# Will this change to a Trainium2 kernel pass its check?

The kernel runs 3 model parts in a row (loftr, wavlm, wan) on the 8 cores of one Trainium2 chip. It is written with Tile and Bass and kept as a source tree under src/, which a build step joins into one file. The check builds it, runs it in the instruction-level simulator with the race detector on, and compares the outputs with a reference. The source before the change passes.

## The change

~~~diff
--- a/src/common/attend.py
+++ b/src/common/attend.py
@@ -1,13 +1,14 @@
 from concourse import mybir
 from src.common import softmax
 BF16 = mybir.dt.bfloat16
-def weights(h, k, *, score, banks, p, pT, neg, total, turn_banks):
+def weights(h, k, *, score, banks, p, pT, neg, total, turn_banks, fill):
     nc, pe, act, dve = h.nc, h.pe, h.act, h.dve
     scored = []
     for b, bank in enumerate(banks):
         for i in range(2):
             ins = score(2 * b + i, bank[:, i * 256 : (i + 1) * 256])
         scored.append(pe.up(ins))
+    fill(3)
     done = {}
     exps = {}
     def maxima(b):
@@ -29,6 +30,8 @@
         view = bank[:, 0:384].bitcast(BF16)
         for i in range(3):
             pair = part * 3 + i
+            if pair in (2, 4):
+                fill(1)
             pe.wait(dve, ready[pair // 2])
             for rt in range(2):
                 at = (i * 2 + rt) * 128
--- a/src/schedule.py
+++ b/src/schedule.py
@@ -82,17 +82,16 @@
     wavlm.feed_forward(h, k, w)
     x.scatter(*((flat(w[f"w_parts{c}"]), flat(w[f"w_part{c}"])) for c in range(2)))
     y0.send(x, l["l_ynat"], w["w_parts1"][:, :, :, :])
-    wan.modulation(h, k, n, 1)
-    x.gather((n["n_modg1"][:, :].rearrange("p (r c) -> p r c", r=8), n["n_msend1"][:, :]))
     wan.rope_tables(h, k, n)
-    wan.keep_warm(h, k, 14)
+    wan.keep_warm(h, k, 8)
     with s.block(h, "stream_cq1", gate=w["w_parts1"]):
         wan_loads.square(s, n, ins, "cq", range(1, 2))
     wavlm.finish(h, k, w)
     wan.input_norm(h, k, n, w)
     x.gather((flat(n["n_ng"]), flat3(n["n_wn"])))
-    wan.spread_rest(h, n)
-    wan.keep_warm(h, k, 20)
+    wan.modulation(h, k, n, 1)
+    x.gather((n["n_modg1"][:, :].rearrange("p (r c) -> p r c", r=8), n["n_msend1"][:, :]))
+    wan.keep_warm(h, k, 10)
     with s.block(h, "stream_cq3", gate=n["n_ng"]):
         wan_loads.square(s, n, ins, "cq", range(2, 4))
         wan_loads.square(s, n, ins, "o", range(0, 2))
@@ -109,6 +108,7 @@
     wan.self_attention(h, k, n)
     x.scatter((flat(n["n_recv"]), flat(n["n_send"])))
     wan.keep_warm(h, k, 14)
+    wan.spread_rest(h, n)
     wan.zeros(h, n)
     wavlm.rows_out(h, k, w)
     with s.block(h, "stream_last", gate=n["n_recv"]):
--- a/src/wan/tokens.py
+++ b/src/wan/tokens.py
@@ -34,6 +34,7 @@
         h, banks=h.bank[2:4], w=quarters(t, "o"), x=mix, bias=t["n_bias"][:, 0, :], pick=k["pick64"],
         ready=[lambda: pe.wait(dve, mixB), lambda: None])
     pe.holds(*(t[f"n_wo{q}"] for q in range(4)), t["n_recv"], at=done[1])
+    filler(h, k, h.bank[5])(3)
     x2 = gated(h, t, banks=h.bank[2:4], done=done, gate=GATE1, base=lambda b: y, out="n_x2")
     counts = []
     for b in range(2):
@@ -56,6 +57,7 @@
             kk = 6 * b + i
             ins = nc.tensor.matmul(total, lhsT=k["ones"][:, :], rhs=t["n_sq"][:, kk, :], start=kk == 0, stop=kk == KT - 1)
     act.wait(pe, pe.up(ins))
+    filler(h, k, h.bank[0])(4)
     scale = norms.rsqrt(h, t["n_rs"][:, :], total, 1.0 / D, EPS, factor=math.log(SCALE))
     dve.wait(act, scale)
     rs = t["n_rs"][:, :].unsqueeze(1).unsqueeze(1).to_broadcast([128, 3, 2, N])
@@ -75,7 +77,8 @@
             )
         return ins
     done = attend.weights(
-        h, k, score=score, banks=h.bank[0:3], p=t["n_p2"], pT=t["n_pT2"], neg=t["n_neg"], total=t["n_tot"], turn_banks=h.bank[3:5]
+        h, k, score=score, banks=h.bank[0:3], p=t["n_p2"], pT=t["n_pT2"], neg=t["n_neg"], total=t["n_tot"], turn_banks=h.bank[3:5],
+        fill=filler(h, k, h.bank[7]),
     )
     for part in range(2):
         bank = h.bank[part]
--- a/src/wavlm/attend.py
+++ b/src/wavlm/attend.py
@@ -1,5 +1,6 @@
 from concourse import mybir
 from src.common import attend
+from src.common.warm import filler
 from src.wavlm.config import N
 BF16 = mybir.dt.bfloat16
 def window_attention(h, k, t):
@@ -12,6 +13,7 @@
         )
     done = attend.weights(
         h, k, score=score, banks=h.bank[0:3], p=t["w_p"], pT=t["w_pT"], neg=t["w_neg"], total=t["w_sum"], turn_banks=h.bank[3:5],
+        fill=filler(h, k, h.bank[7]),
     )
     for part in range(2):
         bank = h.bank[part]
--- a/src/wavlm/layer.py
+++ b/src/wavlm/layer.py
@@ -24,7 +24,7 @@
 def attention(h, k, t):
     with h.section("wavlm_attend"):
         attend.window_attention(h, k, t)
-        h.pe.holds(*_names(t, "kg", "qbd", "pos", "p", "vn", "pT"), k["ident"], k["flip"], *h.bank[0:5])
+        h.pe.holds(*_names(t, "kg", "qbd", "pos", "p", "vn", "pT"), k["ident"], k["flip"], *h.bank[0:5], h.bank[7])
         h.act.holds(*_names(t, "p", "pT", "neg", "sum", "mixT"), *h.bank[0:5])
         h.dve.holds(*_names(t, "p", "pT", "neg", "sum", "mixT"), *h.bank[0:5])
 def close_attention(h, k, t, src, view):
~~~

## Review

The diff moves wan.modulation, wan.spread_rest and a gather in src/schedule.py and adds filler matmuls on banks 7, 5 and 0. This look reads the body of src/schedule.py to answer: what stands between the old and new places of modulation and spread_rest, and which tiles and blocks are declared around them?

~~~text
$ cat -n src/schedule.py | sed -n '50,129p'
50	    wan.mem_columns(h, k, n)
51	    with s.block(h, "stream_wavlm", gate=l["l_pab"], small=[s.late, s.bias]):
52	        loftr_front.later_loads(s, l, ins, ("mup", "mdown"))
53	        wavlm_loads.bias_loads(s.bias, nc.sync, w, ins)
54	        wavlm_loads.loads(s, w, ins, ("k", "v", "q"))
55	        wavlm_loads.small_loads(h, s.late, nc.sync, k, w, ins)
56	        wan_loads.vector_rows(h, s.late, nc.sync, k["rows2"], ins)
57	    loftr.closing(h, k, l, n)
58	    loftr.feed_forward(h, k, l)
59	    wavlm.project(h, s, k, w, l["l_y"], l["l_y"][:, :, 0:NA])
60	    window(x, w)
61	    loftr.rows_out(h, k, l)
62	    wan.keep_warm(h, k, 16)
63	    with s.block(h, "stream_raw", gate=w["w_vn"]):
64	        wavlm_loads.loads(s, w, ins, ("o",))
65	        wan_loads.mod_columns(h, s, n, ins, 0)
66	        wavlm_loads.ffn_loads(s, w, ins)
67	        wan_loads.slot_columns(h, s, n, ins)
68	    wavlm.attention(h, k, w)
69	    wavlm.vector_table(h, k, w)
70	    wan.cond(h, k, n)
71	    wan.modulation(h, k, n, 0)
72	    x.gather((n["n_modg0"][:, :].rearrange("p (r c) -> p r c", r=8), n["n_msend0"][:, :]))
73	    wavlm.close_attention(h, k, w, l["l_y"], l["l_y"][:, :, 0:NA])
74	    x.gather(*((flat(w[f"w_xg{c}"]), flat3(w[f"w_nb{c}"])) for c in range(2)))
75	    wan.spread(h, k, n)
76	    wan.fold(h, n, range(0, 6))
77	    wan.keep_warm(h, k, 14)
78	    with s.block(h, "stream_mod", gate=w["w_xg1"], small=[s.late]):
79	        wan_loads.late_small(h, s.late, nc.sync, n, ins)
80	        wan_loads.mod_columns(h, s, n, ins, 1)
81	        wan_loads.square(s, n, ins, "cq", range(0, 1))
82	    wavlm.feed_forward(h, k, w)
83	    x.scatter(*((flat(w[f"w_parts{c}"]), flat(w[f"w_part{c}"])) for c in range(2)))
84	    y0.send(x, l["l_ynat"], w["w_parts1"][:, :, :, :])
85	    wan.modulation(h, k, n, 1)
86	    x.gather((n["n_modg1"][:, :].rearrange("p (r c) -> p r c", r=8), n["n_msend1"][:, :]))
87	    wan.rope_tables(h, k, n)
88	    wan.keep_warm(h, k, 14)
89	    with s.block(h, "stream_cq1", gate=w["w_parts1"]):
90	        wan_loads.square(s, n, ins, "cq", range(1, 2))
91	    wavlm.finish(h, k, w)
92	    wan.input_norm(h, k, n, w)
93	    x.gather((flat(n["n_ng"]), flat3(n["n_wn"])))
94	    wan.spread_rest(h, n)
95	    wan.keep_warm(h, k, 20)
96	    with s.block(h, "stream_cq3", gate=n["n_ng"]):
97	        wan_loads.square(s, n, ins, "cq", range(2, 4))
98	        wan_loads.square(s, n, ins, "o", range(0, 2))
99	    wan.queries_keys(h, k, n)
100	    x.gather((n["n_sg"][:, :], n["n_srow"][:, :]), pattern="R p f -> S (R p) f")
101	    x.after(n["n_sg"][:, :])
102	    x.gather((n["n_kv2g"][:, :, :, :, :].rearrange("p r t a c -> p r (t a c)"), flat3(n["n_kvs2"][:, :, :, :].rearrange("p t a c -> p t (a c)"))),
103	             stream="quiet")
104	    wan.values_rope(h, k, n)
105	    wan.keep_warm(h, k, 6, bank=5)
106	    x.settle("quiet")
107	    with s.block(h, "stream_co", gate=n["n_sg"]):
108	        wan_loads.square(s, n, ins, "o", range(2, 4))
109	    wan.self_attention(h, k, n)
110	    x.scatter((flat(n["n_recv"]), flat(n["n_send"])))
111	    wan.keep_warm(h, k, 14)
112	    wan.zeros(h, n)
113	    wavlm.rows_out(h, k, w)
114	    with s.block(h, "stream_last", gate=n["n_recv"]):
115	        wan_loads.square(s, n, ins, "co", range(0, 4))
116	    wan.token_stages(h, k, n, w)
117	    with s.block(h, "stream_ffn"):
118	        wan_loads.feed_forward(s, n, ins)
119	    x.gather(*((flat(n[f"n_hg{c}"]), flat3(n[f"n_h3{c}"])) for c in range(4)))
120	    y1.send(x, w["w_ynat"], n["n_hg3"][:, :, :, :])
121	    gate = nc.sync.keepalive_nop([nc.sync.lower_ap(n["n_hg3"][:, :, :, :])])
122	    with tc.issue_after(gate.ins):
123	        y0.store(nc.sync, outs[0][0 : 8 * NA, :], 0, NA)
124	        y0.store(nc.sync, outs[0][8 * NA :, :], NA, NB)
125	        y1.store(nc.sync, outs[1][:, :])
126	    wan.keep_warm(h, k, 12)
127	    x.settle_all()
128	    wan.feed_forward(h, k, n)
129	    x.scatter(*((flat(n[f"n_parts{c}"]), flat(n[f"n_part{c}"])) for c in range(4)))
~~~

The old order is modulation at line 85, finish 91, input_norm 92, spread_rest 94; modulation crosses the stream block at 89, and spread_rest crosses the stream blocks at 96 and 107, queries_keys at 99 and the scatter at 110. This look asks, from those names and the diff's filler: where are modulation, spread_rest, n_modg, n_msend and the modulation table touched?

~~~text
$ grep -rnE 'def (modulation|spread|spread_rest|keep_warm|filler|fold|input_norm|gated)|n_modg|n_msend|n_mw|n_mod|spread_rest|filler\(|GATE1|SCALE1|SHIFT1' src
src/wan/tokens.py:6:from src.wan.config import D, EPS, GATE1, KT, N, SCALE, SCALE2, SHIFT2
src/wan/tokens.py:12:def gated(h, t, *, banks, done, gate, base, out, at=0):
src/wan/tokens.py:19:            t[out][:, cols, :], tiles(bank), t["n_mods"][:, gate + 6 * b : gate + 6 * b + 6].unsqueeze(2).to_broadcast([128, 6, N]), ALU.mult))
src/wan/tokens.py:37:    x2 = gated(h, t, banks=h.bank[2:4], done=done, gate=GATE1, base=lambda b: y, out="n_x2")
src/wan/tokens.py:114:        out=t["n_n"][:, :, :], kt=KT, n=N, eps=EPS, fill=filler(h, k, h.bank[5]), gaps=(5, 8),
src/wan/tokens.py:117:        h, x=t["n_n"], out=None, gain=t["n_mods"][:, SCALE2 : SCALE2 + 12], bias=t["n_mods"][:, SHIFT2 : SHIFT2 + 12], kt=KT,
src/wan/config.py:10:SHIFT1, SCALE1, GATE1, SHIFT2, SCALE2, GATE2 = (12 * i for i in range(6))
src/wan/layer.py:11:        h.act.holds(t["n_mods"], k["vecs2"])
src/wan/layer.py:13:def modulation(h, k, t, part):
src/wan/layer.py:14:    with h.section(f"wan_mod{part}"):
src/wan/layer.py:17:        h.dve.holds(t[f"n_msend{part}"], k["vecs2"], h.bank[7])
src/wan/layer.py:18:def keep_warm(h, k, count, bank=7):
src/wan/layer.py:28:def spread(h, k, t):
src/wan/layer.py:33:def spread_rest(h, t):
src/wan/layer.py:34:    with h.section("wan_spread_rest"):
src/wan/layer.py:37:def fold(h, t, rows):
src/wan/layer.py:48:def input_norm(h, k, t, w):
src/wan/close.py:6:def input_norm(h, k, t, w, ready):
src/wan/plan.py:23:    ("n_modg0", [128, 24], F32, "CK", 15456),
src/wan/plan.py:24:    ("n_modg1", [128, 48], F32, "CK", 15552),
src/wan/plan.py:25:    ("n_mods", [128, 72], F32, "CK", 15744),
src/wan/plan.py:27:    ("n_mod0", [128, 12], BF16, "CK", 16064),
src/wan/plan.py:30:    ("n_msend0", [128, 3], F32, "CK", 16160),
src/wan/plan.py:31:    ("n_msend1", [128, 6], F32, "CK", 16192),
src/wan/mod.py:3:from src.wan.config import B_MOD, B_SLOT, COND, GATE1, SCALE1, SCALE2, SHIFT1
src/wan/mod.py:8:    e = t["n_mods"][:, 0:12]
src/wan/mod.py:25:    dve.up(nc.vector.tensor_tensor(t[f"n_msend{part}"][:, :], bank[:, 0:count], b, ALU.add))
src/wan/mod.py:26:def spread(h, t, part):
src/wan/mod.py:28:    g, m = t[f"n_modg{part}"], t["n_mods"]
src/wan/mod.py:29:    first = 0 if part == 0 else GATE1
src/wan/mod.py:30:    scale = SCALE1 if part == 0 else SCALE2
src/wan/mod.py:32:        nc.vector.tensor_copy(t["n_mod0"][:, :], g[:, SHIFT1 : SHIFT1 + 12])
src/wan/mod.py:42:                rhs=t["n_mod0"][:, kk : kk + 1], start=kk == 0, stop=kk == 11,
src/wan/mod.py:56:def fold(h, t, rows):
src/wan/mod.py:69:            have = act.up(nc.scalar.activation(tmp, low, ACT.Copy, scale=t["n_mods"][:, SCALE1 + 6 + kk : SCALE1 + 7 + kk]))
src/wan/mod.py:72:                wf[:, kk, :, slot, :], top, t["n_mods"][:, SCALE1 + kk : SCALE1 + kk + 1], tmp, ALU.mult, ALU.add)))
src/wan/selfatt.py:29:    fill = filler(h, k, h.bank[0])
src/wavlm/close.py:11:        out=t["w_c"][:, :, :], kt=KT, n=N, eps=EPS, fill=filler(h, k, h.bank[2]),
src/schedule.py:72:    x.gather((n["n_modg0"][:, :].rearrange("p (r c) -> p r c", r=8), n["n_msend0"][:, :]))
src/schedule.py:86:    x.gather((n["n_modg1"][:, :].rearrange("p (r c) -> p r c", r=8), n["n_msend1"][:, :]))
(45 lines in all)
~~~

It showed n_modg1 at CK 15552, n_mods at 15744, n_msend1 at 16192 in src/wan/plan.py, and modulation in src/wan/layer.py, with a DVE hold of bank 7 at line 17. The hazards are modulation's weight bytes reused by the cq streams, a lost wait on n_mods, and the filler banks. Which regions and offsets do wan's tiles, modulation weights included, take in src/wan/plan.py?

~~~text
$ cat -n src/wan/plan.py | sed -n '1,80p'
1	from src.common.arena import BF16, F32
2	ROWS = [
3	    ("n_wmod0", [128, 12, 384], BF16, "W1", 36864),
4	    ("n_wmod1", [128, 12, 768], BF16, "W1", 46080),
5	    *((f"n_wo{q}", [128, 3, 1536], BF16, "W1", 9216 * q) for q in range(4)),
6	    *((f"n_wcq{q}", [128, 3, 1536], BF16, "W1", 36864 + 9216 * q) for q in range(4)),
7	    *((f"n_wco{q}", [128, 3, 1536], BF16, "W2", 9216 * q) for q in range(4)),
8	    ("n_wup", [128, 12, 560], BF16, "W1", 0),
9	    ("n_wdown", [112, 5, 1536], BF16, "W1", 13440),
10	    *((f"n_hg{c}", [128, 8, 3, 64], BF16, "W1", 36864 + 3072 * c) for c in range(4)),
11	    *((f"n_part{c}", [128, 8, 3, 64], BF16, "W1", 49152 + 3072 * c) for c in range(4)),
12	    *((f"n_parts{c}", [128, 8, 3, 64], BF16, "W1", 61440 + 3072 * c) for c in range(4)),
13	    ("n_raw", [128, 12, 3, 256], BF16, "W1", 0),
14	    ("n_wckv", [128, 12, 384], BF16, "WM", 18432),
15	    ("n_wf", [128, 6, 6, 128], BF16, "WF", 0),
16	    ("n_mem", [128, 2, 1536], BF16, "W2", 36864),
17	    ("n_memT", [128, 12, 256], BF16, "W2", 27648),
18	    ("n_junk", [128, 1536], BF16, "AC", 33472),
19	    ("n_junk32", [128, 2, 3, 128], F32, "W2", 30720),
20	    ("n_kvs2", [128, 2, 2, 192], BF16, "WM", 12288),
21	    ("n_kv2g", [128, 8, 2, 2, 192], BF16, "WM", 0),
22	    ("n_k2T", [128, 12, 256], BF16, "WM", 12288),
23	    ("n_modg0", [128, 24], F32, "CK", 15456),
24	    ("n_modg1", [128, 48], F32, "CK", 15552),
25	    ("n_mods", [128, 72], F32, "CK", 15744),
26	    ("n_sc", [128, 12], BF16, "CK", 16032),
27	    ("n_mod0", [128, 12], BF16, "CK", 16064),
28	    ("n_bslot", [128, 8], F32, "CK", 16096),
29	    ("n_btmp", [128, 6], F32, "CK", 16320),
30	    ("n_msend0", [128, 3], F32, "CK", 16160),
31	    ("n_msend1", [128, 6], F32, "CK", 16192),
32	    ("n_gg", [128, 12], F32, "CK", 16224),
33	    ("n_r2", [128, 2], F32, "CK", 16288),
34	    ("n_bias", [12, 4, 128], BF16, "CK", 7264),
35	    ("n_bckv", [1, 384], BF16, "CK", 5152),
36	    ("n_wn", [128, 6, 64], BF16, "AC", 29888),
37	    ("n_ng", [128, 8, 6, 64], BF16, "W2", 18432),
38	    ("n_csn", [128, 12, 64], BF16, "W1", 64512),
39	    ("n_dup", [128, 12, 128], BF16, "W2", 24576),
40	    ("n_cs", [128, 2, 768], BF16, "WM", 24576),
41	    ("n_kq", [128, 1792], BF16, "AC", 0),
42	    ("n_rot", [128, 1792], BF16, "AC", 3584),
43	    ("n_sqr", [128, 2, 512], BF16, "AC", 7168),
44	    ("n_t1", [128, 2, 512], BF16, "AC", 9216),
45	    ("n_t2", [128, 2, 512], BF16, "AC", 33472),
46	    ("n_rk", [128, 512], F32, "AC", 11264),
47	    ("n_p", [128, 3, 512], BF16, "AC", 13312),
48	    ("n_v", [128, 4, 256], BF16, "AC", 16384),
49	    ("n_pT", [128, 4, 768], BF16, "WM", 18432),
50	    ("n_srow", [1, 1024], BF16, "AC", 25280),
51	    ("n_sg", [8, 1024], BF16, "AC", 31424),
52	    ("n_neg", [128, 6], F32, "AC", 23296),
53	    ("n_tot", [128, 6], F32, "AC", 23328),
54	    ("n_rq", [128, 6], F32, "AC", 23360),
55	    ("n_send", [128, 8, 2, 64], BF16, "AC", 18432),
56	    ("n_recv", [128, 8, 2, 64], BF16, "AC", 20480),
57	    ("n_mixB", [128, 4, 64], BF16, "AC", 22784),
58	    ("n_x2", [128, 12, 64], F32, "W2", 36864),
59	    ("n_x2b", [128, 12, 64], BF16, "W2", 39936),
60	    ("n_x3", [128, 12, 64], F32, "W2", 41472),
61	    ("n_x3b", [128, 12, 64], BF16, "W2", 44544),
62	    ("n_q2p", [128, 6, 4, 64], BF16, "AC", 0),
63	    ("n_p2", [128, 6, 256], BF16, "AC", 3072),
64	    ("n_pT2", [128, 12, 128], BF16, "AC", 6144),
65	    ("n_cmix", [128, 12, 64], BF16, "AC", 9216),
66	    ("n_c", [128, 12, 64], F32, "AC", 10752),
67	    ("n_sq", [128, 12, 64], BF16, "AC", 13824),
68	    ("n_n", [128, 12, 64], BF16, "AC", 15360),
69	    *((f"n_h3{c}", [128, 3, 64], BF16, "AC", 16896 + 384 * c) for c in range(4)),
70	    ("n_rs", [128, 64], F32, "AC", 22528),
71	    ("n_hid", [112, 5, 512], BF16, "WM", 18432),
72	    ("n_y", [128, 12, 64], BF16, "AC", 0),
73	    ("n_ynat0", [64, 768], BF16, "AC", 3072),
74	    ("n_ynat1", [64, 768], BF16, "AC", 4608),
75	    ("n_yall0", [64, 8, 768], BF16, "WM", 0),
76	    ("n_yall1", [64, 8, 768], BF16, "AC", 6144),
77	]
~~~

The earlier grep placed modulation in src/wan/layer.py and the n_msend write at src/wan/mod.py line 25. This look follows that write: which weight tiles, PSUM bank, waits and counts does modulation for part 1 use, and what does spread for part 1 read and write in n_mods?

~~~text
$ cat -n src/wan/mod.py | sed -n '1,80p'
1	from concourse import bass, mybir
2	from src.common.consts import HALF
3	from src.wan.config import B_MOD, B_SLOT, COND, GATE1, SCALE1, SCALE2, SHIFT1
4	ALU, ACT = mybir.AluOpType, mybir.ActivationFunctionType
5	def silu(h, k, t):
6	    nc, act, dve = h.nc, h.act, h.dve
7	    cond = k["vecs2"][:, COND : COND + 12]
8	    e = t["n_mods"][:, 0:12]
9	    act.wait(dve, dve.up(nc.vector.tensor_scalar(e, cond, -1.0, 80.0, ALU.mult, ALU.min)))
10	    dve.wait(act, act.up(nc.scalar.activation(e, e, ACT.Exp)))
11	    dve.then(nc.vector.tensor_scalar(e, e, 1.0, None, ALU.add))
12	    dve.then(nc.vector.reciprocal(e, e))
13	    return dve.up(nc.vector.tensor_tensor(t["n_sc"][:, :], e, cond, ALU.mult))
14	def columns(h, k, t, bank, part):
15	    nc, pe, dve = h.nc, h.pe, h.dve
16	    first, count = (0, 3) if part == 0 else (3, 6)
17	    for n in range(count):
18	        for kk in range(12):
19	            ins = nc.tensor.matmul(
20	                bank[:, n : n + 1], lhsT=t[f"n_wmod{part}"][:, kk, n * 128 : n * 128 + 128], rhs=t["n_sc"][:, kk : kk + 1],
21	                start=kk == 0, stop=kk == 11,
22	            )
23	    dve.wait(pe, pe.up(ins))
24	    b = k["vecs2"][:, B_MOD + first : B_MOD + first + count]
25	    dve.up(nc.vector.tensor_tensor(t[f"n_msend{part}"][:, :], bank[:, 0:count], b, ALU.add))
26	def spread(h, t, part):
27	    nc, dve = h.nc, h.dve
28	    g, m = t[f"n_modg{part}"], t["n_mods"]
29	    first = 0 if part == 0 else GATE1
30	    scale = SCALE1 if part == 0 else SCALE2
31	    if part == 0:
32	        nc.vector.tensor_copy(t["n_mod0"][:, :], g[:, SHIFT1 : SHIFT1 + 12])
33	    dve.then(nc.vector.tensor_copy(m[:, first : first + g.shape[1]], g[:, :]))
34	    return dve.up(nc.vector.tensor_scalar(m[:, scale : scale + 12], g[:, scale - first : scale - first + 12], 1.0, None, ALU.add))
35	def slot_bias(h, k, t, bank, ready):
36	    nc, pe, dve = h.nc, h.pe, h.dve
37	    pe.wait(dve, ready)
38	    for i in range(6):
39	        for kk in range(12):
40	            ins = nc.tensor.matmul(
41	                bank[:, i : i + 1], lhsT=t["n_raw"][:, kk, i // 2, (i % 2) * 128 : (i % 2) * 128 + 128],
42	                rhs=t["n_mod0"][:, kk : kk + 1], start=kk == 0, stop=kk == 11,
43	            )
44	    dve.wait(pe, pe.up(ins))
45	    pair = bank[:, 0:6].rearrange("p (a e) -> p a e", e=2)
46	    out = t["n_bslot"][:, 0:6].rearrange("p (a e) -> p a e", e=2)
47	    tmp = t["n_btmp"][:, 0:6].rearrange("p (a e) -> p a e", e=2)
48	    mask = [k["percore"][:, HALF + i : HALF + i + 1] for i in range(2)]
49	    for slot in range(2):
50	        ins = nc.vector.tensor_scalar(tmp[:, :, slot], pair[:, :, 0], mask[slot], None, ALU.mult)
51	    dve.then(ins)
52	    for slot in range(2):
53	        ins = nc.vector.scalar_tensor_tensor(out[:, :, slot], pair[:, :, 1], mask[1 - slot], tmp[:, :, slot], ALU.mult, ALU.add)
54	    dve.then(ins)
55	    return dve.up(nc.vector.tensor_tensor(t["n_bslot"][:, 0:6], t["n_bslot"][:, 0:6], k["vecs2"][:, B_SLOT : B_SLOT + 6], ALU.add))
56	def fold(h, t, rows):
57	    nc, act, dve = h.nc, h.act, h.dve
58	    wf = t["n_wf"][:, :, :, :].rearrange("p k (a e) c -> p k a e c", e=2)
59	    halves = [h.me(e) % 2 for e in (nc.scalar, nc.vector)]
60	    done = []
61	    for kk in rows:
62	        for slot in range(2):
63	            at = [x * 128 if slot == 0 else (1 - x) * 128 for x in halves]
64	            low = t["n_raw"][:, 6 + kk, :, bass.ds(at[0], 128)]
65	            top = t["n_raw"][:, kk, :, bass.ds(at[1], 128)]
66	            tmp = t["n_junk32"][:, slot, :, :]
67	            if len(done) > 1:
68	                act.wait(dve, done[-2])
69	            have = act.up(nc.scalar.activation(tmp, low, ACT.Copy, scale=t["n_mods"][:, SCALE1 + 6 + kk : SCALE1 + 7 + kk]))
70	            dve.wait(act, have)
71	            done.append(dve.up(nc.vector.scalar_tensor_tensor(
72	                wf[:, kk, :, slot, :], top, t["n_mods"][:, SCALE1 + kk : SCALE1 + kk + 1], tmp, ALU.mult, ALU.add)))
~~~

n_wmod1 lies in W1 from 46080, 12*768*2=18432 bytes to 64512, and n_wcq1 in W1 from 36864+9216=46080, 3*1536*2=9216 bytes: modulation, which reads n_wmod1 at src/wan/mod.py line 20, now follows the cq1 load. From src.common.arena and the names holds and block in the diff's files: where are holds and block defined?

~~~text
$ grep -rnE 'def (holds|block|section|gather|scatter|square|mod_columns|after|settle|wait|up|then|drop|free|open|alloc|tile|__init__|__getitem__|send|rope_tables)\b|overlap|release|tile_pool|claim|_alloc|\bdeps?\b' src
src/wan/layer.py:42:def rope_tables(h, k, t):
src/wan/loads.py:8:    def up(dst, src):
src/wan/loads.py:34:def mod_columns(h, s, t, ins, part):
src/wan/loads.py:48:def square(s, t, ins, name, parts):
src/wavlm/qkv.py:19:    def up(dst, src):
src/common/arena.py:12:    def __init__(self, nc):
src/common/stream.py:5:    def __init__(self, tc):
src/common/stream.py:11:    def block(self, h, name, gate=None, small=()):
src/common/lanes.py:4:    def __init__(self, tc, engine, name):
src/common/lanes.py:6:    def up(self, ins, by=1):
src/common/lanes.py:10:    def then(self, ins):
src/common/lanes.py:13:    def wait(self, lane, count):
src/common/lanes.py:16:    def holds(self, *tensors, at=None):
src/common/lanes.py:19:    def __init__(self, tc):
src/common/lanes.py:37:    def section(self, name, extra=()):
src/common/root.py:2:    def __init__(self, nc, name, rows, dtype):
src/common/root.py:10:    def send(self, x, src, after):
src/common/ffn.py:4:def up(h, *, x, w, bias, hid, tiles, rows, banks):
src/common/matmul.py:38:def square(h, *, banks, w, x, bias, pick, ready, n=64):
src/common/exchange.py:8:    def __init__(self, tc):
src/common/exchange.py:13:    def settle(self, stream):
src/common/exchange.py:43:    def gather(self, *pairs, pattern=GATHER, stream=None):
src/common/exchange.py:45:    def scatter(self, *pairs, pattern=SCATTER):
src/common/exchange.py:47:    def after(self, arrived):
src/loftr/front.py:64:    def wait(tile, kk):
src/build.py:44:    def __init__(self, name):
~~~

lanes.py line 16 has holds, line 37 section, stream.py line 11 block. Whether modulation's read of n_wmod1 is ordered with the cq1 load turns on these. What do holds and section do: explicit semaphore counts, or Tile dependencies declared to the scheduler?

~~~text
$ cat -n src/common/lanes.py | sed -n '1,80p'
1	from contextlib import contextmanager
2	LN_EXP, GELU = "natural_log_exp_and_others", "gelu_apprx_tanh_and_others"
3	class Lane:
4	    def __init__(self, tc, engine, name):
5	        self.e, self.sem, self.n, self.held = engine, tc.alloc_semaphore(name), 0, []
6	    def up(self, ins, by=1):
7	        ins.then_inc(self.sem, by)
8	        self.n += by
9	        return self.n
10	    def then(self, ins):
11	        self.wait(self, self.up(ins))
12	        return self.n
13	    def wait(self, lane, count):
14	        if count:
15	            self.e.wait_ge(lane.sem, count)
16	    def holds(self, *tensors, at=None):
17	        self.held.append((at, [t[:] for t in tensors]))
18	class Hands:
19	    def __init__(self, tc):
20	        self.tc, self.nc = tc, tc.nc
21	        nc = tc.nc
22	        self.pe, self.act, self.dve, self.pool = (
23	            Lane(tc, e, n) for e, n in ((nc.tensor, "pe"), (nc.scalar, "act"), (nc.vector, "dve"), (nc.gpsimd, "pool"))
24	        )
25	        self.sp = Lane(tc, nc.sync, "sp")
26	        self.lanes = [self.pe, self.act, self.dve, self.pool, self.sp]
27	        self._me = {}
28	        self.bank = [nc.alloc_psum_tensor(f"bank{i}", [128, 512]) for i in range(8)]
29	    def me(self, engine):
30	        key = str(engine.engine)
31	        if key not in self._me:
32	            self._me[key] = engine.partition_id()
33	        return self._me[key]
34	    def table(self, name):
35	        self.nc.scalar.preload_act_table_set(name)
36	    @contextmanager
37	    def section(self, name, extra=()):
38	        done = {}
39	        lanes = [*self.lanes, *extra]
40	        for lane in lanes:
41	            lane.n, lane.held = 0, []
42	        with self.tc.tile_critical(name=name, done=done):
43	            yield
44	            for lane in lanes:
45	                assert lane.n or not lane.held, f"{name}: {lane.sem} holds tensors but never counts"
46	                if lane.n:
47	                    done[(lane.sem, lane.n)] = []
48	                for at, tensors in lane.held:
49	                    done.setdefault((lane.sem, at or lane.n), []).extend(tensors)
~~~

From the hazard that the cq1 load overwrites n_wmod1 at W1 46080, this look asks: what does block in src/common/stream.py do with its gate and with queue order?

~~~text
$ cat -n src/common/stream.py | sed -n '1,60p'
1	from contextlib import contextmanager
2	from src.common.lanes import Lane
3	RING = 16
4	class Stream:
5	    def __init__(self, tc):
6	        self.tc = tc
7	        self.ring = [Lane(tc, tc.nc.sync, f"ring{i}") for i in range(RING)]
8	        self.turn = 0
9	        self.at = {}
10	    @contextmanager
11	    def block(self, h, name, gate=None, small=()):
12	        with h.section(name, [*self.ring, *small]):
13	            if gate is not None:
14	                sp = self.tc.nc.sync
15	                h.sp.up(sp.keepalive_nop([sp.lower_ap(gate[:])]))
16	                h.sp.holds(gate)
17	            yield
18	    def load(self, dst, src, holds, engine=None):
19	        lane = self.ring[self.turn % RING]
20	        self.turn += 1
21	        engine = engine or self.tc.nc.sync
22	        if lane.n:
23	            engine.wait_ge(lane.sem, lane.n)
24	        lane.up(engine.dma_start(out=dst, in_=src), 16)
25	        lane.holds(holds, at=lane.n)
26	        return lane, lane.n
27	    def tiles(self, key, dst, w, ks=None):
28	        src = weight_view(w)
29	        for i, k in enumerate(range(src.shape[1]) if ks is None else ks):
30	            self.at[(*key, k)] = self.load(dst[:, k if ks is None else i, :], src[:, k, :], dst)
31	def weight_view(w):
32	    return w.rearrange("(k p) n -> p k n", p=128)
~~~

The diff's modulation and spread_rest calls resolve to src/wan/layer.py lines 13 and 33 from the earlier grep. This look asks: which tiles and banks do those sections hold, and what does the section for part 1 declare on n_wmod1, n_sc, n_mods and bank 7?

~~~text
$ cat -n src/wan/layer.py | sed -n '1,80p'
1	from src.common import ffn
2	from src.common.lanes import GELU
3	from src.common.warm import warm
4	from src.wan import close, crosskv, mod, qkv, rope, selfatt, tokens
5	from src.wan.config import B_UP, KA, KB, KT, QA, QB, UP_ROWS, UP_TILES
6	def _names(t, *ns):
7	    return [t["n_" + n] for n in ns]
8	def cond(h, k, t):
9	    with h.section("wan_cond"):
10	        mod.silu(h, k, t)
11	        h.act.holds(t["n_mods"], k["vecs2"])
12	        h.dve.holds(*_names(t, "sc", "mods"), k["vecs2"])
13	def modulation(h, k, t, part):
14	    with h.section(f"wan_mod{part}"):
15	        mod.columns(h, k, t, h.bank[7], part)
16	        h.pe.holds(*_names(t, f"wmod{part}", "sc"), h.bank[7])
17	        h.dve.holds(t[f"n_msend{part}"], k["vecs2"], h.bank[7])
18	def keep_warm(h, k, count, bank=7):
19	    with h.section("warm"):
20	        warm(h, k, h.bank[bank], count)
21	        h.pe.holds(k["ident"], h.bank[bank])
22	def mem_columns(h, k, t):
23	    with h.section("wan_mem"):
24	        crosskv.turn_mem(h, k, t, h.bank[0:3])
25	        h.pe.holds(*_names(t, "mem", "memT"), k["ident"], *h.bank[0:3])
26	        h.act.holds(t["n_memT"], h.bank[1])
27	        h.dve.holds(t["n_memT"], h.bank[0], h.bank[2])
28	def spread(h, k, t):
29	    with h.section("wan_spread"):
30	        mod.slot_bias(h, k, t, h.bank[5], mod.spread(h, t, 0))
31	        h.pe.holds(*_names(t, "raw", "mod0"), h.bank[5])
32	        h.dve.holds(*_names(t, "mod0", "modg0", "mods", "bslot", "btmp"), k["vecs2"], k["percore"], h.bank[5])
33	def spread_rest(h, t):
34	    with h.section("wan_spread_rest"):
35	        mod.spread(h, t, 1)
36	        h.dve.holds(*_names(t, "modg1", "mods"))
37	def fold(h, t, rows):
38	    with h.section("wan_fold"):
39	        mod.fold(h, t, rows)
40	        h.act.holds(*_names(t, "raw", "mods", "junk32"))
41	        h.dve.holds(*_names(t, "raw", "mods", "wf", "junk32"))
42	def rope_tables(h, k, t):
43	    with h.section("wan_tables"):
44	        rope.tables(h, k, t, h.bank[4:6])
45	        h.pe.holds(t["n_dup"], k["ident"], *h.bank[4:6])
46	        h.act.holds(t["n_cs"], h.bank[5])
47	        h.dve.holds(*_names(t, "csn", "dup", "cs"), h.bank[4])
48	def input_norm(h, k, t, w):
49	    with h.section("wan_input"):
50	        close.input_norm(h, k, t, w, lambda i: None)
51	        h.pe.holds(w["w_y"], w["w_sq"], k["ones"], *h.bank[6:8])
52	        h.act.holds(w["w_c"], w["w_sq"], w["w_rs"], h.bank[7])
53	        h.dve.holds(w["w_y"], w["w_c"], w["w_rs"], t["n_wn"], *h.bank[6:8])
54	def queries_keys(h, k, t):
55	    with h.section("wan_qk"):
56	        qkv.project(h, k, t)
57	        h.pe.holds(*_names(t, "ng", "wf", "sqr"), k["cols"], *h.bank[0:6])
58	        h.act.holds(*_names(t, "sqr", "bslot"), *h.bank[0:6])
59	        h.dve.holds(*_names(t, "kq", "bslot"), k["vecs2"], *h.bank[0:6])
60	def values_rope(h, k, t):
61	    with h.section("wan_rope"):
62	        done = []
63	        for i, slot in enumerate((KA, KB, QA, QB)):
64	            done.append(rope.rotate(
65	                h, k, t, at=qkv.AT[slot], n=qkv.WIDTH[slot], bank=h.bank[i], buffer=i % 2, free=done[i - 2] if i > 1 else 0,
66	                table=512 if slot == QB else 0))
67	        qkv.values(h, t)
68	        h.pe.holds(*_names(t, "ng", "wf", "kq"), k["swap"], *h.bank[0:4], *h.bank[6:8])
69	        h.act.holds(t["n_v"], *h.bank[6:8])
70	        h.dve.holds(*_names(t, "v", "kq", "cs", "t1", "t2", "rot"), *h.bank[0:4], *h.bank[6:8])
71	def self_attention(h, k, t):
72	    with h.section("wan_selfatt"):
73	        keys, rq = selfatt.scales(h, k, t)
74	        selfatt.attention(h, k, t, keys, rq)
75	        h.pe.holds(*_names(t, "sg", "rot", "p", "v", "pT"), k["ones"], k["ident"], *h.bank)
76	        h.act.holds(*_names(t, "rk", "rq", "p", "neg", "tot", "pT", "send", "bslot"), *h.bank)
77	        h.dve.holds(*_names(t, "rk", "rq", "rot", "p", "neg", "tot", "pT", "send", "bslot"), k["percore"], *h.bank)
78	def zeros(h, t):
79	    with h.section("wan_zeros"):
80	        h.pool.up(h.nc.gpsimd.memset(t["n_q2p"][:, :, 1:3, :], 0.0))
~~~

layer.py answers that the section holds n_wmod1, n_sc and bank 7 on the PE and that spread_rest holds n_modg1 and n_mods; sections are tile_critical blocks with lists of held tensors. How do the tiles listed at one address, n_wmod1 and n_wcq1 in W1, become memory in src/common/arena.py: one shared tensor, or separate tensors at fixed offsets?

~~~text
$ cat -n src/common/arena.py | sed -n '1,60p'
1	from concourse import mybir
2	BF16, F32 = mybir.dt.bfloat16, mybir.dt.float32
3	SIZES = dict(W1=73728, W2=46080, WM=27648, WF=9216, CK=16384, AC=38912)
4	def region_starts():
5	    at, out = 0, {}
6	    for name, size in SIZES.items():
7	        out[name] = at
8	        at += size
9	    return out, at
10	STARTS, TOTAL = region_starts()
11	class Arena:
12	    def __init__(self, nc):
13	        self.nc = nc
14	        self.base = -(-nc.sbuf_base // 32) * 32
15	        self.fence = nc.alloc_sbuf_tensor("arena", [128, TOTAL], mybir.dt.uint8, align_bytes=32)
16	        self.placed = {}
17	    def place(self, name, shape, dtype, region, offset=0):
18	        size = mybir.dt.size(dtype)
19	        for n in shape[1:]:
20	            size *= n
21	        assert offset % 32 == 0 and offset + size <= SIZES[region], (name, offset, size, region)
22	        t = self.nc.alloc_sbuf_tensor_at(name, list(shape), dtype, offset=self.base + STARTS[region] + offset)
23	        self.placed[name] = t
24	        return t
25	    def plan(self, rows):
26	        return {name: self.place(name, shape, dtype, region, offset) for name, shape, dtype, region, offset in rows}
~~~

The schedule's stream_cq1 calls square with range(1, 2) and stream_mod calls mod_columns with part 1, both defined in src/wan/loads.py at lines 34 and 48. This look asks: which tile and bytes does each write, so is n_wcq1 in fact the tile filled in stream_cq1?

~~~text
$ cat -n src/wan/loads.py | sed -n '1,60p'
1	from concourse import bass
2	from src.common.stream import weight_view
3	from src.wan.config import B_MOD, B_SLOT, B_UP, COND, G_CK, G_CQ, G_SLOT
4	def slots(me):
5	    return (me // 2) * 3 + (me % 2) * 2, (me // 2) * 3 + 1
6	def vector_rows(h, lane, engine, rows, ins):
7	    lane.holds(rows)
8	    def up(dst, src):
9	        lane.up(engine.dma_start(out=dst, in_=src), 16)
10	    def lines(name):
11	        return ins["wan_" + name].rearrange("(n p) -> n p", p=128)
12	    up(rows[COND : COND + 12, :], ins["wan_cond"].rearrange("o (n p) -> (o n) p", p=128))
13	    me = h.me(engine)
14	    up(rows[B_MOD : B_MOD + 3, :], lines("b_mod")[bass.ds(me * 3, 3), :])
15	    up(rows[B_MOD + 3 : B_MOD + 9, :], lines("b_mod")[bass.ds(me * 6 + 24, 6), :])
16	    heads = slots(me)
17	    for i, name in enumerate(("b_q", "b_k", "b_v")):
18	        for j in range(2):
19	            up(rows[B_SLOT + 2 * i + j : B_SLOT + 2 * i + j + 1, :], lines(name)[bass.ds(heads[j], 1), :])
20	    for i, name in enumerate(("g_qn", "g_kn")):
21	        for j in range(2):
22	            up(rows[G_SLOT + 2 * i + j : G_SLOT + 2 * i + j + 1, :], lines(name)[bass.ds(heads[j], 1), :])
23	    up(rows[G_CQ : G_CQ + 12, :], lines("g_cqn"))
24	    up(rows[G_CK : G_CK + 12, :], lines("g_ckn"))
25	    up(rows[B_UP : B_UP + 5, 0:112], ins["wan_b_up"].rearrange("(n p) -> n p", p=112))
26	def mem_rows(s, t, ins):
27	    s.tiles(("n", "mem"), t["n_mem"], ins["wan_mem"])
28	def cross_columns(s, t, ins):
29	    for i, name in enumerate(("w_ck", "w_cv")):
30	        src = weight_view(ins["wan_" + name])
31	        for q in range(3):
32	            rows = slice(4 * q, 4 * q + 4)
33	            s.load(t["n_wckv"][:, rows, i * 192 : i * 192 + 192], src[:, rows, :], t["n_wckv"])
34	def mod_columns(h, s, t, ins, part):
35	    me = h.me(h.nc.sync)
36	    first, width = (me * 384, 384) if part == 0 else (me * 768 + 3072, 768)
37	    src = weight_view(ins["wan_w_mod"])
38	    for q in range(4):
39	        rows = slice(3 * q, 3 * q + 3)
40	        s.load(t[f"n_wmod{part}"][:, rows, :], src[:, rows, bass.ds(first, width)], t[f"n_wmod{part}"])
41	def slot_columns(h, s, t, ins):
42	    me = h.me(h.nc.sync)
43	    first = (me // 2) * 3 + me % 2
44	    for i, name in enumerate(("w_q", "w_k", "w_v")):
45	        for q in range(3):
46	            rows = slice(4 * q, 4 * q + 4)
47	            s.load(t["n_raw"][:, rows, i, :], weight_view(ins["wan_" + name])[:, rows, bass.ds(first * 128, 256)], t["n_raw"])
48	def square(s, t, ins, name, parts):
49	    for q in parts:
50	        s.tiles(("n", name), t[f"n_w{name}{q}"], ins["wan_w_" + name], range(3 * q, 3 * q + 3))
51	def feed_forward(s, t, ins):
52	    src = weight_view(ins["wan_w_up"])
53	    for q in range(4):
54	        rows = slice(3 * q, 3 * q + 3)
55	        s.load(t["n_wup"][:, rows, :], src[:, rows, :], t["n_wup"])
56	    src = ins["wan_w_down"].rearrange("(k p) n -> p k n", p=112)
57	    for q in range(5):
58	        s.load(t["n_wdown"][:, q, :], src[:, q, :], t["n_wdown"])
59	def bias_rows(lane, engine, t, ins):
60	    for i, name in enumerate(("b_ck", "b_cv")):
~~~

The stale-read class depends on what the libraries check. From tile_critical in src/common/lanes.py line 42, this look asks: where in lib/concourse is a read of bytes that another tensor has since overwritten, or that are unwritten, detected, and with what message?

~~~text
$ grep -rnE 'overwritten|clobber|uninitiali[sz]ed|[Ss]tale|another tensor|different tensor|def tile_critical|last_writer|shadow' lib/concourse
(library or docs, not printed)
~~~

arena.py shows separate tensors at fixed offsets, and loads.py that square fills n_wcq1. Does lib/concourse word such a check differently: bytes written through one tensor and read through another?

~~~text
$ grep -rnE 'through another|other tensor|tensor'"'"'?s bytes|alias(es|ed|ing)? (read|tensor|writ)|wrong tensor|written (through|as|under|by) (a|an|the|another|other)|reads? .*(no longer|not its own|never wrote|never written)|bytes .*(belong|own)|class ShadowMemory|program order' lib/concourse
(library or docs, not printed)
~~~

The decisive bytes are read: n_wcq1 lies on the first half of n_wmod1. Filler bank sharing in src/wan/tokens.py and src/wavlm stays open. Does the check report the modulation read of replaced weights?

## Verdict

1. The diff moves wan.modulation part 1 from line 85 of src/schedule.py to after input_norm and its gather (92-93). Block stream_cq1 (89-90) now precedes it.
2. Modulation reads n_wmod1 (src/wan/mod.py 19-22). It is loaded in stream_mod (schedule 80, src/wan/loads.py 34-40). src/wan/plan.py line 4 puts it in W1 at 46080, 12*768*2=18432 bytes, to 64512.
3. stream_cq1 fills n_wcq1 (loads.py 48-50). plan.py line 6 puts it in W1 at 36864+9216=46080, 3*1536*2=9216 bytes, to 55296. That is rows 0 to 5 of n_wmod1: 6*768*2=9216.
4. src/common/arena.py line 22 places separate tensors at fixed offsets. Before, modulation read ahead of the overwrite. Now its section (src/wan/layer.py 13-17) follows the load, and nothing reloads n_wmod1. Order by address likely makes the matmul wait for the cq1 load, so a race is unlikely; the bytes are then the other tensor's.
5. n_wcq2 and n_wcq3 load at line 97, after the new place, so they add nothing. spread_rest (layer.py 33-36) reads n_modg1 and writes n_mods; the fold at line 76 still precedes it.
6. Open: the fillers on banks 0, 5 and 7 and the hold added in src/wavlm/layer.py; their banks were not followed in src/wan/tokens.py.
7. The heaviest risk fires: a read of SBUF that is now another tensor's.

Forecast: bad read.

## The check

~~~text
tile_stack_loftr_wavlm_wan.py: 40 modules, 2064 lines
E   concourse.bass_interp.WorkerFailure: Worker process crashed during simulation: 1 (exit code 1), 2 (exit code 1), 3 (exit code 1), 4 (exit code 1), 5 (exit code 1), 6 (exit code 1), 7 (exit code 1), 8 (exit code 1)
E   Worker 1 raised RuntimeError: Attempt to read data for sbuf tensor timed_kernel/n_wmod1_185 (id: 98) accessed memory that's potentially conflicting with
E     - timed_kernel/n_wcq1_191 (debug: Some(OpDebugInfo(OpDebugInfoData { op_name: None, tensorizer_id: None, filename: Some("tile_stack_loftr_wavlm_wan.py"), lineno: Some(25), bass_funcname: Some("common_arena__Arena.place"), kernel_name: Some("test_tile_stack_loftr_wavlm_wan:timed_kernel"), 
E    [len(self.mem_ids) = 191]
E   caused by RuntimeError: in instruction I-3757: OpDebugInfo(OpDebugInfoData { op_name: None, tensorizer_id: None, filename: Some("tile_stack_loftr_wavlm_wan.py"), lineno: Some(1154), bass_funcname: Some("wan_mod__columns"), kernel_name: Some("test_tile_stack_loftr_wavlm_wan:timed_kernel"), 
E   (The other workers' errors are in this exception's `raised`, and on stderr.)
1 failed
~~~

## Finding the cause

The message answers yes: n_wmod1's read found bytes last written through n_wcq1. Moving the n_wcq1 load behind modulation, into stream_cq3, is likely one cure. The fillers on banks 0, 5 and 7, left open above, come next: which banks do the wan token sections below line 80 of src/wan/layer.py hold?

~~~text
$ cat -n src/wan/layer.py | sed -n '78,130p'
78	def zeros(h, t):
79	    with h.section("wan_zeros"):
80	        h.pool.up(h.nc.gpsimd.memset(t["n_q2p"][:, :, 1:3, :], 0.0))
81	        h.pool.holds(t["n_q2p"])
82	def token_stages(h, k, t, w):
83	    with h.section("wan_tokens"):
84	        x2b = tokens.output(h, k, t, w["w_y"][:, :, :], lambda: crosskv.normal_keys(h, k, t))
85	        crosskv.turn_keys(h, k, t, [h.bank[i] for i in (0, 1, 4)])
86	        q = tokens.queries(h, k, t, x2b)
87	        cmix = tokens.cross(h, k, t, q)
88	        x3b = tokens.cross_output(h, k, t, cmix)
89	        tokens.second_norm(h, k, t, x3b)
90	        h.table(GELU)
91	        h.pe.holds(*_names(t, "mixB", "bias", "x2b", "sq", "q2p", "k2T", "p2", "pT2", "kv2g", "cmix", "wco0", "wco1", "wco2", "wco3", "x3b"))
92	        h.pe.holds(k["pick64"], k["ones"], k["ident"], *h.bank)
93	        h.act.holds(*_names(t, "x2", "x2b", "sq", "rs", "p2", "neg", "tot", "pT2", "cmix", "x3", "x3b", "c", "n", "mods", "kv2g", "junk", "r2", "gg", "k2T"), *h.bank)
94	        h.dve.holds(*_names(t, "mixB", "x2", "mods", "q2p", "rs", "neg", "tot", "p2", "pT2", "cmix", "x3", "c", "n", "kv2g", "gg", "r2", "k2T"), w["w_y"], k["vecs2"], *h.bank)
95	def feed_forward(h, k, t):
96	    with h.section("wan_ffn"):
97	        bias = k["vecs2"][:, B_UP : B_UP + 5]
98	        x = _names(t, *(f"hg{c}" for c in range(4)))
99	        have = ffn.up(h, x=x, w=t["n_wup"], bias=bias, hid=t["n_hid"], tiles=UP_TILES, rows=UP_ROWS, banks=h.bank)
100	        h.pool.wait(h.act, have[0])
101	        for b in range(2):
102	            ins = h.nc.gpsimd.memset(t[f"n_yall{b}"][:, :, :], 0.0)
103	        h.pool.up(ins)
104	        h.pool.holds(*_names(t, "yall0", "yall1"))
105	        part = _names(t, *(f"part{c}" for c in range(4)))
106	        ffn.down(h, hid=t["n_hid"], w=t["n_wdown"], part=part, tiles=UP_TILES, rows=UP_ROWS, banks=h.bank, have=have, reuse=UP_TILES)
107	        h.pe.holds(*x, *_names(t, "wup", "wdown", "hid"), *h.bank)
108	        h.act.holds(t["n_hid"], k["vecs2"], *h.bank)
109	        h.dve.holds(*h.bank)
110	def finish(h, k, t):
111	    with h.section("wan_finish"):
112	        close.finish(h, k, t)
113	        h.pe.holds(*_names(t, "parts0", "parts1", "parts2", "parts3", "bias", "y"), k["pick64"], k["ident"], *h.bank[0:4])
114	        h.act.holds(*_names(t, "x2", "y"), *h.bank[0:4])
115	        h.dve.holds(*_names(t, "x2", "x3", "mods"), *h.bank[0:4])
~~~

The diff puts fillers on banks 5, 0 and 7 inside src/wan/tokens.py. Which waits stand at each filler in those banks?

~~~text
$ cat -n src/wan/tokens.py | sed -n '22,101p'
22	def halves(wait, counts):
23	    return [lambda c=c: wait(c) for c in counts]
24	def output(h, k, t, y, meanwhile):
25	    nc, pe, act, dve = h.nc, h.pe, h.act, h.dve
26	    recv = t["n_recv"]
27	    pairs = recv[:, :, :, :].rearrange("p (j e) a n -> p j e a n", e=2)
28	    mixB = dve.up(nc.vector.tensor_tensor(t["n_mixB"][:, :, :], pairs[:, :, 0, 1, :], pairs[:, :, 1, 1, :], ALU.add))
29	    meanwhile()
30	    def mix(head):
31	        j, i = divmod(head, 3)
32	        return t["n_mixB"][:, j, :] if i == 1 else recv[:, 2 * j + i // 2, 0, :]
33	    done = matmul.square(
34	        h, banks=h.bank[2:4], w=quarters(t, "o"), x=mix, bias=t["n_bias"][:, 0, :], pick=k["pick64"],
35	        ready=[lambda: pe.wait(dve, mixB), lambda: None])
36	    pe.holds(*(t[f"n_wo{q}"] for q in range(4)), t["n_recv"], at=done[1])
37	    filler(h, k, h.bank[5])(3)
38	    x2 = gated(h, t, banks=h.bank[2:4], done=done, gate=GATE1, base=lambda b: y, out="n_x2")
39	    counts = []
40	    for b in range(2):
41	        act.wait(dve, x2[b])
42	        counts.append(act.up(nc.scalar.copy(t["n_x2b"][:, 6 * b : 6 * b + 6, :], t["n_x2"][:, 6 * b : 6 * b + 6, :])))
43	    return counts
44	def queries(h, k, t, x2b):
45	    nc, pe, act, dve = h.nc, h.pe, h.act, h.dve
46	    banks = h.bank[5:7]
47	    done = matmul.square(
48	        h, banks=banks, w=quarters(t, "cq"), x=t["n_x2b"], bias=t["n_bias"][:, 1, :], pick=k["pick64"],
49	        ready=halves(lambda c: pe.wait(act, c), x2b))
50	    pe.holds(*(t[f"n_wcq{q}"] for q in range(4)), at=done[1])
51	    total = h.bank[7][:, 0:N]
52	    for b, bank in enumerate(banks):
53	        act.wait(pe, done[b])
54	        sq = act.up(nc.scalar.activation(t["n_sq"][:, 6 * b : 6 * b + 6, :], tiles(bank), ACT.Square))
55	        pe.wait(act, sq)
56	        for i in range(6):
57	            kk = 6 * b + i
58	            ins = nc.tensor.matmul(total, lhsT=k["ones"][:, :], rhs=t["n_sq"][:, kk, :], start=kk == 0, stop=kk == KT - 1)
59	    act.wait(pe, pe.up(ins))
60	    filler(h, k, h.bank[0])(4)
61	    scale = norms.rsqrt(h, t["n_rs"][:, :], total, 1.0 / D, EPS, factor=math.log(SCALE))
62	    dve.wait(act, scale)
63	    rs = t["n_rs"][:, :].unsqueeze(1).unsqueeze(1).to_broadcast([128, 3, 2, N])
64	    for b, bank in enumerate(banks):
65	        out = t["n_q2p"][:, 3 * b : 3 * b + 3, 0:4:3, :]
66	        ins = nc.vector.tensor_tensor(out, bank[:, 0:384].rearrange("p (a e n) -> p a e n", e=2, n=N), rs, ALU.mult)
67	    return dve.up(ins)
68	def cross(h, k, t, q):
69	    have = []
70	    nc, pe, act, dve = h.nc, h.pe, h.act, h.dve
71	    pe.wait(dve, q)
72	    def score(pair, out):
73	        for hh in range(2):
74	            ins = nc.tensor.matmul(
75	                out, lhsT=t["n_q2p"][:, pair, 2 * hh : 2 * hh + 2, :], rhs=t["n_k2T"][:, 2 * pair + hh, :],
76	                start=hh == 0, stop=hh == 1, skip_group_check=True,
77	            )
78	        return ins
79	    done = attend.weights(
80	        h, k, score=score, banks=h.bank[0:3], p=t["n_p2"], pT=t["n_pT2"], neg=t["n_neg"], total=t["n_tot"], turn_banks=h.bank[3:5],
81	        fill=filler(h, k, h.bank[7]),
82	    )
83	    for part in range(2):
84	        bank = h.bank[part]
85	        pe.wait(*done[part])
86	        for i in range(6):
87	            head = part * 6 + i
88	            for rt in range(2):
89	                q = t["n_pT2"][:, (head // 2) * 2 + rt, (head % 2) * N : (head % 2) * N + N]
90	                for core, c, width, row in pieces(head):
91	                    ins = nc.tensor.matmul(
92	                        bank[row : row + width, i * N : i * N + N], lhsT=t["n_kv2g"][:, core, rt, 1, c : c + width], rhs=q,
93	                        start=rt == 0, stop=rt == 1, skip_group_check=True,
94	                    )
95	        mixed = pe.up(ins)
96	        lane, copy = (act, nc.scalar.copy) if part else (dve, nc.vector.tensor_copy)
97	        lane.wait(pe, mixed)
98	        have.append((lane, lane.up(copy(t["n_cmix"][:, part * 6 : part * 6 + 6, :], tiles(bank)))))
99	    return have
100	def cross_output(h, k, t, cmix):
101	    nc, pe, act, dve = h.nc, h.pe, h.act, h.dve
~~~

The cure under study drops block stream_cq1 with its gate w_parts1, which also orders that block after the scatter. Where else does src/ name w_parts1, n_ng, the cq tiles, and what else does the plan place in W1 that n_wcq1 could meet when loaded later?

~~~text
$ grep -rnE 'w_parts|"W1"|n_wcq|stream_cq|"cq"|n_ng|"ng"' src
src/wan/tokens.py:48:        h, banks=banks, w=quarters(t, "cq"), x=t["n_x2b"], bias=t["n_bias"][:, 1, :], pick=k["pick64"],
src/wan/tokens.py:50:    pe.holds(*(t[f"n_wcq{q}"] for q in range(4)), at=done[1])
src/wan/layer.py:57:        h.pe.holds(*_names(t, "ng", "wf", "sqr"), k["cols"], *h.bank[0:6])
src/wan/layer.py:68:        h.pe.holds(*_names(t, "ng", "wf", "kq"), k["swap"], *h.bank[0:4], *h.bank[6:8])
src/wan/plan.py:3:    ("n_wmod0", [128, 12, 384], BF16, "W1", 36864),
src/wan/plan.py:4:    ("n_wmod1", [128, 12, 768], BF16, "W1", 46080),
src/wan/plan.py:5:    *((f"n_wo{q}", [128, 3, 1536], BF16, "W1", 9216 * q) for q in range(4)),
src/wan/plan.py:6:    *((f"n_wcq{q}", [128, 3, 1536], BF16, "W1", 36864 + 9216 * q) for q in range(4)),
src/wan/plan.py:8:    ("n_wup", [128, 12, 560], BF16, "W1", 0),
src/wan/plan.py:9:    ("n_wdown", [112, 5, 1536], BF16, "W1", 13440),
src/wan/plan.py:10:    *((f"n_hg{c}", [128, 8, 3, 64], BF16, "W1", 36864 + 3072 * c) for c in range(4)),
src/wan/plan.py:11:    *((f"n_part{c}", [128, 8, 3, 64], BF16, "W1", 49152 + 3072 * c) for c in range(4)),
src/wan/plan.py:12:    *((f"n_parts{c}", [128, 8, 3, 64], BF16, "W1", 61440 + 3072 * c) for c in range(4)),
src/wan/plan.py:13:    ("n_raw", [128, 12, 3, 256], BF16, "W1", 0),
src/wan/plan.py:37:    ("n_ng", [128, 8, 6, 64], BF16, "W2", 18432),
src/wan/plan.py:38:    ("n_csn", [128, 12, 64], BF16, "W1", 64512),
src/wan/qkv.py:8:    ng, wf = t["n_ng"], t["n_wf"]
src/wan/qkv.py:60:                    out, lhsT=t["n_ng"][:, r, kk, :], rhs=t["n_wf"][:, kk, VA : VA + 2, :], start=kk == 0, stop=kk == 5,
src/wavlm/close.py:31:    done = ffn.fold(h, k, parts=[t["w_parts0"], t["w_parts1"]], bias=t["w_bias"][:, 4, :], bank=bank)
src/wavlm/plan.py:32:    *((f"w_parts{c}", [128, 8, 3, 64], BF16, "W2", 12288 + 3072 * c) for c in range(2)),
src/schedule.py:81:        wan_loads.square(s, n, ins, "cq", range(0, 1))
src/schedule.py:83:    x.scatter(*((flat(w[f"w_parts{c}"]), flat(w[f"w_part{c}"])) for c in range(2)))
src/schedule.py:84:    y0.send(x, l["l_ynat"], w["w_parts1"][:, :, :, :])
src/schedule.py:87:    with s.block(h, "stream_cq1", gate=w["w_parts1"]):
src/schedule.py:88:        wan_loads.square(s, n, ins, "cq", range(1, 2))
src/schedule.py:91:    x.gather((flat(n["n_ng"]), flat3(n["n_wn"])))
src/schedule.py:95:    with s.block(h, "stream_cq3", gate=n["n_ng"]):
src/schedule.py:96:        wan_loads.square(s, n, ins, "cq", range(2, 4))
src/loftr/plan.py:3:    ("l_wk", [128, 6, 768], BF16, "W1", 0),
src/loftr/plan.py:4:    ("l_wv", [128, 6, 768], BF16, "W1", 9216),
src/loftr/plan.py:5:    ("l_wq", [128, 6, 768], BF16, "W1", 18432),
src/loftr/plan.py:6:    ("l_wo", [128, 6, 768], BF16, "W1", 27648),
src/loftr/plan.py:7:    ("l_wup", [128, 6, 1536], BF16, "W1", 36864),
src/loftr/plan.py:8:    ("l_wdown", [128, 12, 768], BF16, "W1", 55296),
~~~

The grep answers that w_parts1 ends at W2 12288+3072*2=18432, where n_ng starts, and that n_wmod1 and n_wcq1 start at the same byte of W1, 46080. The new filler at src/wan/tokens.py line 60 writes bank 0, which turn_keys got at layer.py line 85. Which wait does the PE take in turn_keys of src/wan/crosskv.py?

~~~text
$ grep -rnE 'def |bank|wait|\.up\(|for |copy' src/wan/crosskv.py
7:def turn_mem(h, k, t, banks):
9:    for b, bank in enumerate(banks):
10:        view = bank[:, :].bitcast(BF16)
11:        for i in range(4):
12:            for tt in range(2):
16:        turned = pe.up(ins)
17:        lane, copy = (act, nc.scalar.copy) if b % 2 else (dve, nc.vector.tensor_copy)
18:        lane.wait(pe, turned)
19:        have = lane.up(copy(t["n_memT"][:, b * 4 : b * 4 + 4, :], view.rearrange("p (k r) -> p k r", r=256)))
20:        pe.wait(lane, have)
21:def project(h, k, t, banks):
24:    for tt, bank in enumerate(banks):
25:        out = bank[:, 0:384]
27:        for kk in range(12):
29:        counts.append(pe.up(ins))
31:def store(h, t, banks, counts):
33:    for tt, bank in enumerate(banks):
34:        lane, copy = (act, nc.scalar.copy) if tt else (dve, nc.vector.tensor_copy)
35:        lane.wait(h.pe, counts[tt])
36:        lane.holds(t["n_kvs2"], at=lane.up(copy(t["n_kvs2"][:, tt, :, :], bank[:, 0:384].rearrange("p (a c) -> p a c", a=2))))
37:def pieces(head):
40:def _rows(t, tt):
42:def normal_keys(h, k, t):
46:    for tt in range(2):
49:    dve.wait(act, norms.rsqrt(h, t["n_r2"][:, :], t["n_r2"][:, :], 1.0 / D, EPS))
50:    for tt in range(2):
52:    dve.up(ins)
53:def turn_keys(h, k, t, banks):
55:    pe.wait(dve, dve.n)
56:    act.wait(dve, dve.n)
57:    for b, bank in enumerate(banks):
58:        view = bank[:, :].bitcast(BF16)
59:        for i in range(4):
61:            for tt in range(2):
62:                for core, c, width, row in pieces(head):
65:        turned = pe.up(ins)
67:        lane.wait(pe, turned)
68:        for i in range(4):
75:        lane.up(ins)
~~~

The fillers come from src/common/warm.py, imported by the diff in src/wavlm/attend.py. What do filler and warm write in the bank, and do they signal a semaphore?

~~~text
$ grep -rnE . src/common/warm.py
1:def warm(h, k, bank, count):
2:    rhs = k["ident"][:, :].unsqueeze(1).to_broadcast([128, 4, 128])
3:    for _ in range(count):
4:        ins = h.nc.tensor.matmul(bank[:, :], lhsT=k["ident"][:, :], rhs=rhs, start=True, stop=True)
5:    return h.pe.up(ins)
6:def filler(h, k, bank):
7:    def fill(count):
8:        if count:
9:            warm(h, k, bank, count)
10:    return fill
~~~

check.log bears on whether another error stands beside n_wmod1. Which instructions and tensors do the workers' errors name?

~~~text
$ grep -rnE 'RuntimeError|RaceCondition|conflicting|SemaphoreRace|uninitialized' check.log
17:RuntimeError: in instruction I-3757: OpDebugInfo(OpDebugInfoData { op_name: None, tensorizer_id: None, filename: Some("tile_stack_loftr_wavlm_wan.py"), lineno: Some(1154), bass_funcname: Some("wan_mod__columns"), kernel_name: Some("test_tile_stack_loftr_wavlm_wan:timed_kernel"), an
33:RuntimeError: Attempt to read data for sbuf tensor timed_kernel/n_wmod1_185 (id: 98) accessed memory that's potentially conflicting with
37:RuntimeError: in instruction I-3757: OpDebugInfo(OpDebugInfoData { op_name: None, tensorizer_id: None, filename: Some("tile_stack_loftr_wavlm_wan.py"), lineno: Some(1154), bass_funcname: Some("wan_mod__columns"), kernel_name: Some("test_tile_stack_loftr_wavlm_wan:timed_kernel"), an
53:RuntimeError: Attempt to read data for sbuf tensor timed_kernel/n_wmod1_185 (id: 98) accessed memory that's potentially conflicting with
57:RuntimeError: in instruction I-3757: OpDebugInfo(OpDebugInfoData { op_name: None, tensorizer_id: None, filename: Some("tile_stack_loftr_wavlm_wan.py"), lineno: Some(1154), bass_funcname: Some("wan_mod__columns"), kernel_name: Some("test_tile_stack_loftr_wavlm_wan:timed_kernel"), an
73:RuntimeError: Attempt to read data for sbuf tensor timed_kernel/n_wmod1_185 (id: 98) accessed memory that's potentially conflicting with
77:RuntimeError: in instruction I-3757: OpDebugInfo(OpDebugInfoData { op_name: None, tensorizer_id: None, filename: Some("tile_stack_loftr_wavlm_wan.py"), lineno: Some(1154), bass_funcname: Some("wan_mod__columns"), kernel_name: Some("test_tile_stack_loftr_wavlm_wan:timed_kernel"), an
93:RuntimeError: Attempt to read data for sbuf tensor timed_kernel/n_wmod1_185 (id: 98) accessed memory that's potentially conflicting with
97:RuntimeError: in instruction I-3757: OpDebugInfo(OpDebugInfoData { op_name: None, tensorizer_id: None, filename: Some("tile_stack_loftr_wavlm_wan.py"), lineno: Some(1154), bass_funcname: Some("wan_mod__columns"), kernel_name: Some("test_tile_stack_loftr_wavlm_wan:timed_kernel"), an
113:RuntimeError: Attempt to read data for sbuf tensor timed_kernel/n_wmod1_185 (id: 98) accessed memory that's potentially conflicting with
117:RuntimeError: in instruction I-3757: OpDebugInfo(OpDebugInfoData { op_name: None, tensorizer_id: None, filename: Some("tile_stack_loftr_wavlm_wan.py"), lineno: Some(1154), bass_funcname: Some("wan_mod__columns"), kernel_name: Some("test_tile_stack_loftr_wavlm_wan:timed_kernel"), a
133:RuntimeError: Attempt to read data for sbuf tensor timed_kernel/n_wmod1_185 (id: 98) accessed memory that's potentially conflicting with
[cut]
~~~

filler writes the whole bank and raises the PE count without any wait; the printed lines of check.log name n_wmod1 as the tensor read. Bank 0 at tokens.py line 60 therefore depends on who copies turn_keys' first bank. Which lane copies bank 0 in src/wan/crosskv.py lines 53 to 75, and does PE wait on it before line 60?

~~~text
$ cat -n src/wan/crosskv.py | sed -n '40,76p'
40	def _rows(t, tt):
41	    return t["n_kv2g"][:, :, tt, 0, :]
42	def normal_keys(h, k, t):
43	    nc, act, dve = h.nc, h.act, h.dve
44	    vecs = k["vecs2"]
45	    nc.vector.tensor_tensor(t["n_gg"][:, :], vecs[:, G_CQ : G_CQ + 12], vecs[:, G_CK : G_CK + 12], ALU.mult)
46	    for tt in range(2):
47	        junk = t["n_junk"][:, :].rearrange("p (r c) -> p r c", r=8)
48	        act.then(nc.scalar.activation(junk, _rows(t, tt), ACT.Square, accum_out=t["n_r2"][:, tt : tt + 1]))
49	    dve.wait(act, norms.rsqrt(h, t["n_r2"][:, :], t["n_r2"][:, :], 1.0 / D, EPS))
50	    for tt in range(2):
51	        ins = nc.vector.tensor_scalar(_rows(t, tt), _rows(t, tt), t["n_r2"][:, tt : tt + 1], None, ALU.mult)
52	    dve.up(ins)
53	def turn_keys(h, k, t, banks):
54	    nc, pe, act, dve = h.nc, h.pe, h.act, h.dve
55	    pe.wait(dve, dve.n)
56	    act.wait(dve, dve.n)
57	    for b, bank in enumerate(banks):
58	        view = bank[:, :].bitcast(BF16)
59	        for i in range(4):
60	            head = b * 4 + i
61	            for tt in range(2):
62	                for core, c, width, row in pieces(head):
63	                    out = view[row : row + width, i * 256 + tt * 128 : i * 256 + tt * 128 + 128]
64	                    ins = nc.tensor.transpose(out, _rows(t, tt)[:, core, c : c + width], k["ident"][:, :])
65	        turned = pe.up(ins)
66	        lane = act if b % 2 else dve
67	        lane.wait(pe, turned)
68	        for i in range(4):
69	            head = b * 4 + i
70	            out, src, g = t["n_k2T"][:, head, :], view[:, i * 256 : i * 256 + 256], t["n_gg"][:, head : head + 1]
71	            if lane is act:
72	                ins = nc.scalar.activation(out, src, ACT.Copy, scale=g)
73	            else:
74	                ins = nc.vector.tensor_scalar(out, src, g, None, ALU.mult)
75	        lane.up(ins)
~~~

In the changed kernel attend.weights calls fill(3) and fill(1) on bank 7; this look asks which waits and PE counts in src/common/attend.py stand around these calls, and whether a count taken before a fill is still the one waited for?

~~~text
$ cat -n src/common/attend.py | sed -n '1,60p'
1	from concourse import mybir
2	from src.common import softmax
3	BF16 = mybir.dt.bfloat16
4	def weights(h, k, *, score, banks, p, pT, neg, total, turn_banks, fill):
5	    nc, pe, act, dve = h.nc, h.pe, h.act, h.dve
6	    scored = []
7	    for b, bank in enumerate(banks):
8	        for i in range(2):
9	            ins = score(2 * b + i, bank[:, i * 256 : (i + 1) * 256])
10	        scored.append(pe.up(ins))
11	    fill(3)
12	    done = {}
13	    exps = {}
14	    def maxima(b):
15	        dve.wait(pe, scored[b])
16	        top = softmax.row_max(h, banks[b][:, :].rearrange("p (a r) -> p a r", a=2), neg[:, 2 * b : 2 * b + 2])
17	        act.wait(dve, top)
18	        for pair in (2 * b, 2 * b + 1):
19	            src = banks[b][:, (pair % 2) * 256 : (pair % 2) * 256 + 256]
20	            exps[pair] = softmax.row_exp(h, src, p[:, pair, :], neg[:, pair : pair + 1], total[:, pair : pair + 1])
21	    def normal(b):
22	        dve.wait(act, exps[2 * b + 1])
23	        return softmax.divide(h, p, total, slice(2 * b, 2 * b + 2))
24	    maxima(0)
25	    maxima(1)
26	    ready = [normal(0)]
27	    maxima(2)
28	    ready += [normal(1), normal(2)]
29	    for part, bank in enumerate(turn_banks):
30	        view = bank[:, 0:384].bitcast(BF16)
31	        for i in range(3):
32	            pair = part * 3 + i
33	            if pair in (2, 4):
34	                fill(1)
35	            pe.wait(dve, ready[pair // 2])
36	            for rt in range(2):
37	                at = (i * 2 + rt) * 128
38	                ins = nc.tensor.transpose(view[:, at : at + 128], p[:, pair, rt * 128 : (rt + 1) * 128], k["ident"][:, :])
39	        turned = pe.up(ins)
40	        lane, copy = (act, nc.scalar.copy) if part else (dve, nc.vector.tensor_copy)
41	        lane.wait(pe, turned)
42	        done[part] = (lane, lane.up(copy(pT[:, part * 6 : part * 6 + 6, :], view.rearrange("p (a t) -> p a t", t=128))))
43	    return done
~~~

turn_keys reads its first bank, bank 0, on the DVE (crosskv.py line 66), and attend.py's fills leave the scored counts intact. Line 60 of tokens.py writes bank 0; the PE waits printed in queries are on ACT counts, those of the n_x2b copies (line 49) and of the squares (line 55). Does matmul.square of src/common/matmul.py make the PE wait on the DVE after turn_keys?

~~~text
$ cat -n src/common/matmul.py | sed -n '30,75p'
30	        cols = slice(i * width, (i + 1) * width)
31	        out = bank[0:n, 0:width]
32	        nc.tensor.matmul(out, lhsT=ones[0:1, 0:n], rhs=bias[0:1, cols], start=True, stop=False)
33	        for k in range(kt):
34	            if wait is not None:
35	                wait(i, k)
36	            ins = nc.tensor.matmul(out, lhsT=x[:, k, 0:n], rhs=w[:, k, cols], start=False, stop=k == kt - 1)
37	    return ins
38	def square(h, *, banks, w, x, bias, pick, ready, n=64):
39	    counts = []
40	    for b, bank in enumerate(banks):
41	        bias_cols(h.nc, bank[:, 0 : 6 * n], bias, pick, 6, n, first=6 * b)
42	    for half in range(2):
43	        ready[half]()
44	        for b, bank in enumerate(banks):
45	            ins = weight_cols(h.nc, bank, w, x, range(6 * half, 6 * half + 6), 6, n, first=6 * b, last=half == 1)
46	            if half:
47	                counts.append(h.pe.up(ins))
48	    return counts
~~~

The printed lines of matmul.py show no PE wait on the DVE, and the ACT's last wait on the DVE before the counts that the PE waits for in queries (crosskv.py line 56) stands ahead of turn_keys' DVE copy, so bank 0 at tokens.py line 60 is unordered against that copy; that hazard is separate from the printed message and stays open. This patch moves the n_wcq1 load behind modulation. Does the kernel pass with the n_wmod1 read cured, or does another message follow?

The message names a read of n_wmod1 in mod.columns that meets bytes of n_wcq1. src/wan/plan.py puts n_wmod1 in W1 from 46080 for 12*768*2=18432 bytes and n_wcq1 from 36864+9216=46080 for 3*1536*2=9216 bytes. stream_mod loads n_wmod1 at line 80 of src/schedule.py. The change put wan.modulation(h, k, n, 1) behind stream_cq1, lines 87 and 88, which writes n_wcq1 over rows 0 to 5 before the matmuls at src/wan/mod.py lines 19 to 22 read them. The patch keeps modulation in its new place, under the n_ng gather, and loads n_wcq1 in stream_cq3, which follows modulation and already loads n_wcq2 and n_wcq3.

~~~diff
--- a/src/schedule.py
+++ b/src/schedule.py
@@ -84,8 +84,6 @@
     y0.send(x, l["l_ynat"], w["w_parts1"][:, :, :, :])
     wan.rope_tables(h, k, n)
     wan.keep_warm(h, k, 8)
-    with s.block(h, "stream_cq1", gate=w["w_parts1"]):
-        wan_loads.square(s, n, ins, "cq", range(1, 2))
     wavlm.finish(h, k, w)
     wan.input_norm(h, k, n, w)
     x.gather((flat(n["n_ng"]), flat3(n["n_wn"])))
@@ -93,7 +91,7 @@
     x.gather((n["n_modg1"][:, :].rearrange("p (r c) -> p r c", r=8), n["n_msend1"][:, :]))
     wan.keep_warm(h, k, 10)
     with s.block(h, "stream_cq3", gate=n["n_ng"]):
-        wan_loads.square(s, n, ins, "cq", range(2, 4))
+        wan_loads.square(s, n, ins, "cq", range(1, 4))
         wan_loads.square(s, n, ins, "o", range(0, 2))
     wan.queries_keys(h, k, n)
     x.gather((n["n_sg"][:, :], n["n_srow"][:, :]), pattern="R p f -> S (R p) f")
~~~

The n_wmod1 message should go away, since n_wcq1 is now written after modulation. A pass is not certain: the filler on bank 0 at tokens.py line 60 follows no PE wait on the DVE copy of turn_keys in the printed lines, so a RaceCondition on bank 0 is likely the next message.

~~~text
tile_stack_loftr_wavlm_wan.py: 40 modules, 2062 lines
E   concourse.bass_interp.WorkerRaceCondition: Worker process crashed during simulation: 1 (exit code 1), 2 (exit code 1), 3 (exit code 1), 4 (exit code 1), 5 (exit code 1), 6 (exit code 1), 7 (exit code 1), 8 (exit code 1)
E   Worker 1 raised bass_rust.PsumBankConflict: PSUM bank conflict (core 0): PE WRITE(bank0) and the earlier DVE READ(bank0) both use PSUM bank 0, partitions 0-31, and nothing orders them: the earlier instruction is DVE instruction #170 and engine PE is only synchronized with DVE instructions through #166. Two engines may not access one 2048-byte PSUM bank within the same 32-partition quadrant at the same time, reads included and whether or not their bytes overlap (here partitions 0-127 on DVE and 0-127 on PE): the bank is one single-ported RAM per partition and the hardware does not arbitrate. On trn2 the NEFF runs to completion and NRT reports TRAINIUM_NC_ERROR_TYPE_PSUM_COLLISION (NRT_EXEC_COMPLETED_WITH_ERR, code 1004), a colliding read can return corrupted data and a colliding Activation or DVE write is mostly dropped; measured for every pairing of a PE write, an Activation read or write and a DVE read or write in one block, clean across quadrants and across banks. Order the two with a semaphore wait, or put them on different banks. (neuron-cc's scheduler fences such pairs, in a
E   Prior Instruction I-4489 : DVE TensorScalarPtr out=[dt.bfloat16@timed_kernel/n_k2T_221_set+768:[[3072, 128], [1, 256]]] in=[dt.bfloat16@bank0_set+768:[[1024, 128], [1, 256]], dt.float32@timed_kernel/n_gg_231_set+3:[[12, 128], [1, 1]]] op0=AluOpType.mult reverse0=False op1=AluOpType.bypass reverse1=False apply_transpose=False is_tensor_scalar_addr=False is_scalar_tensor_tensor=False is_tensor_tensor_scan=False negate_second_output=False  update:S[dve]++1 layer=timed_kernel
E   Current Instruction I-4689 :  PE Matmult out=[dt.float32@bank0_set:[[512, 128], [1, 512]]] in=[dt.bfloat16@timed_kernel/ident_94_set:[[128, 128], [0, 4], [1, 128]], dt.bfloat16@timed_kernel/ident_94_set:[[128, 128], [1, 128]]] start_tensor_calc=True stop_tensor_calc=True tile_size=(128, 128) tile_position=(0, 0)  layer=timed_kernel
E   Prior READ AP: PhysicalAccessPattern(ap=[[1024, 128], [1, 256]], offset=768, dtype=dt.bfloat16, dynamic_ap_info=None, memref='bank0', memsetref='bank0_set', shape_register=None, bass_ap=None)
E   Current WRITE AP: PhysicalAccessPattern(ap=[[512, 128], [1, 512]], offset=0, dtype=dt.float32, dynamic_ap_info=None, memref='bank0', memsetref='bank0_set', shape_register=None, bass_ap=None)
E   Prior Instruction Traceback:
E     File "test_sim_stack_loftr_wavlm_wan.py", line 1161, in test_tile_stack_loftr_wavlm_wan
E       _rtest()
E     File "test_sim_stack_loftr_wavlm_wan.py", line 867, in test_tile_stack_loftr_wavlm_wan
E       _ret = tile_stack_loftr_wavlm_wan_kernel(tc, ins, outs)
E     File "src/main.py:17, in tile_stack_loftr_wavlm_wan_kernel
E       schedule__run(tc, ins, outs)
E     File "src/schedule.py:114, in schedule__run
E       wan_layer__token_stages(h, k, n, w)
E     File "src/wan/layer.py:85, in wan_layer__token_stages
E       wan_crosskv__turn_keys(h, k, t, [h.bank[i] for i in (0, 1, 4)])
E     File "src/wan/crosskv.py:74, in wan_crosskv__turn_keys
E       ins = nc.vector.tensor_scalar(out, src, g, None, wan_crosskv__ALU.mult)
E   Current Instruction Traceback:
E     File "test_sim_stack_loftr_wavlm_wan.py", line 1161, in test_tile_stack_loftr_wavlm_wan
E       _rtest()
E     File "test_sim_stack_loftr_wavlm_wan.py", line 867, in test_tile_stack_loftr_wavlm_wan
E       _ret = tile_stack_loftr_wavlm_wan_kernel(tc, ins, outs)
E     File "src/main.py:17, in tile_stack_loftr_wavlm_wan_kernel
E       schedule__run(tc, ins, outs)
E     File "src/schedule.py:114, in schedule__run
E       wan_layer__token_stages(h, k, n, w)
E     File "src/wan/layer.py:86, in wan_layer__token_stages
E       q = wan_tokens__queries(h, k, t, x2b)
E     File "src/wan/tokens.py:60, in wan_tokens__queries
E       common_warm__filler(h, k, h.bank[0])(4)
E     File "src/common/warm.py:9, in fill
E       common_warm__warm(h, k, bank, count)
E     File "src/common/warm.py:4, in common_warm__warm
E       ins = h.nc.tensor.matmul(bank[:, :], lhsT=k["ident"][:, :], rhs=rhs, start=True, stop=True)
E   (The other workers' errors are in this exception's `raised`, and on stderr.)
1 failed
~~~

Yes, the n_wmod1 message is gone, and the next one is a PsumBankConflict on bank 0: PE at tokens.py line 60 against DVE at crosskv.py line 74, with PE ordered through DVE #166 and not #170. Bank 2 is a candidate: which engine reads bank 2 in gated, and does x2's count cover that read?

~~~text
$ cat -n src/wan/tokens.py | sed -n '8,23p'
8	def tiles(bank, n=N):
9	    return bank[:, 0 : 6 * n].rearrange("p (k n) -> p k n", n=n)
10	def quarters(t, name):
11	    return lambda k: t[f"n_w{name}{k // 3}"][:, k % 3, :]
12	def gated(h, t, *, banks, done, gate, base, out, at=0):
13	    nc, dve = h.nc, h.dve
14	    counts = []
15	    for b, bank in enumerate(banks):
16	        cols = slice(at + 6 * b, at + 6 * b + 6)
17	        dve.wait(h.pe, done[b])
18	        dve.then(nc.vector.tensor_tensor(
19	            t[out][:, cols, :], tiles(bank), t["n_mods"][:, gate + 6 * b : gate + 6 * b + 6].unsqueeze(2).to_broadcast([128, 6, N]), ALU.mult))
20	        counts.append(dve.up(nc.vector.tensor_tensor(t[out][:, cols, :], t[out][:, cols, :], base(b), ALU.add)))
21	    return counts
22	def halves(wait, counts):
23	    return [lambda c=c: wait(c) for c in counts]
~~~

gated answers it: the DVE reads bank 2 in tokens.py lines 18 and 19, waits for itself there, and raises the count of x2[0] at line 20. The ACT waits for that count at line 41, and queries passes the ACT count to the PE at line 49. With the filler of line 60 on bank 2, does the kernel pass?

The message names a PE matmul on bank 0 from tokens.py line 60 and an earlier DVE read of bank 0 from crosskv.py line 74, with the PE ordered through DVE #166 while the read is #170. turn_keys gets banks 0, 1 and 4 at layer.py line 85 and copies the first on the DVE (crosskv.py line 66). The added filler starts its matmul without a wait (warm.py line 4), and queries gives the PE the ACT counts at lines 49 and 55. Bank 2 was read in gated at line 19, before x2[0]; that count reaches the PE through the ACT at lines 41, 42 and 49, and turn_keys does not use bank 2. Scores on bank 2 follow later on the PE itself (attend.py line 9).

~~~diff
--- a/src/wan/tokens.py
+++ b/src/wan/tokens.py
@@ -57,7 +57,7 @@
             kk = 6 * b + i
             ins = nc.tensor.matmul(total, lhsT=k["ones"][:, :], rhs=t["n_sq"][:, kk, :], start=kk == 0, stop=kk == KT - 1)
     act.wait(pe, pe.up(ins))
-    filler(h, k, h.bank[0])(4)
+    filler(h, k, h.bank[2])(4)
     scale = norms.rsqrt(h, t["n_rs"][:, :], total, 1.0 / D, EPS, factor=math.log(SCALE))
     dve.wait(act, scale)
     rs = t["n_rs"][:, :].unsqueeze(1).unsqueeze(1).to_broadcast([128, 3, 2, N])
~~~

The bank conflict should go away, because the DVE read of bank 2 reaches the PE through x2[0] and the ACT copy before line 60. A pass is likely.

~~~text
tile_stack_loftr_wavlm_wan.py: 40 modules, 2062 lines
Relative error of output 0 in the simulator: 3.018e-03
Relative error of output 1 in the simulator: 8.437e-03
Relative error of output 2 in the simulator: 8.076e-03
1 passed
~~~

The fix was run again with one part left out at a time (lines of the changed kernel):
- src/schedule.py:87: needed; without it: E   concourse.bass_interp.WorkerFailure: Worker process crashed during simulation: 1 (exit code 1), 2 (exit code 1), 3 (exit code 1), 4 (exit code 1), 5 (exit code 1), 6 (exit code 1), 7 (exit code 1)
- src/schedule.py:96: needed; without it: E   concourse.bass_interp.WorkerFailure: Worker process crashed during simulation: 1 (exit code 1), 2 (exit code 1), 3 (exit code 1), 4 (exit code 1), 5 (exit code 1), 6 (exit code 1), 7 (exit code 1)
- src/wan/tokens.py:60: needed; without it: E   concourse.bass_interp.WorkerRaceCondition: Worker process crashed during simulation: 1 (exit code 1), 2 (exit code 1), 3 (exit code 1), 4 (exit code 1), 5 (exit code 1), 6 (exit code 1), 7 (exit c

## Why

src/wan/plan.py gives n_wmod1 the W1 bytes 46080 to 64512 and n_wcq1 the bytes 46080 to 55296. The change put wan.modulation part 1 behind stream_cq1 in src/schedule.py, so its matmuls met bytes last written through n_wcq1; the first run names both tensors. With n_wcq1 loaded in stream_cq3, behind modulation, that message was gone.

The first try left the filler at src/wan/tokens.py line 60 on bank 0: the PE was synchronized with the DVE through #166, while turn_keys' read there was #170 (PsumBankConflict). On bank 2, whose earlier DVE read reaches the PE through x2[0] and the ACT, the check passed.

Before the change and in the version that passed, modulation stood ahead of the n_wcq1 load on its bytes; in the first run it stood behind that load, and the check failed.

Read before the verdict: src/schedule.py:50-129, src/wan/plan.py:1-80, src/wan/mod.py:1-80, src/common/lanes.py:1-80, src/common/stream.py:1-60, src/wan/layer.py:1-80, src/common/arena.py:1-60, src/wan/loads.py:1-60.
